# Will this change to a Trainium2 kernel pass its check?

The kernel runs 3 model parts in a row (starcoder3, gmlpb, pe) on the 8 cores of one Trainium2 chip. It is written with Tile and Bass and kept as a source tree under src/, which a build step joins into one file. The check builds it, runs it in the instruction-level simulator with the race detector on, and compares the outputs with a reference. The source before the change passes.

## The change

~~~diff
--- a/src/common/collect.py
+++ b/src/common/collect.py
@@ -2,8 +2,6 @@
     return k.mem["pick"][:, 128 - 16 * t : 128 - 16 * t + rows]
 def shifted(k, count, shift, rows):
     return k.mem["wide"][0:count, 128 - shift : 128 - shift + rows]
-def row_pick(k, row, rows):
-    return k.mem["ident"][:, row : row + 1].to_broadcast([128, rows])
 def add_parts(k, bank, received, rows, extra):
     psum = k.bank(bank)[0:rows, :]
     pairs = [(picker(k, t, rows), part) for t, part in enumerate(received)] + extra
--- a/src/common/setup.py
+++ b/src/common/setup.py
@@ -21,8 +21,6 @@
     with section(k, "matrices"):
         k.pool.memset(m["ones"][:], 1.0)
         k.pool.memset(m["vec_rows1"][:], 0.0)
-        for which in range(2):
-            k.pool.memset(m[f"sc_bias{which}"][:], 0.0)
         consts.half_turn(k, m["half_turn"][:])
         consts.causal_mask(k, m["causal"][:])
         consts.window_mask(k, m["window"][:])
--- a/src/gmlpb/layer.py
+++ b/src/gmlpb/layer.py
@@ -4,6 +4,7 @@
 from src.common.setup import turn_vectors
 from src.gmlpb import features, loads, positions, rows
 from src.gmlpb.config import ROWS, TILES
+from src.pe import layer as pe_layer
 from src.pe.config import SCALE
 def vectors(k):
     with section(k, "gm_vectors"):
@@ -41,6 +42,8 @@
         k.rest.send(meet, others)
         for one in outputs:
             one.send(meet)
+    if b:
+        pe_layer.loads_all(k)
     rows.collect(k, b, x, out)
 def run(k):
     m = k.mem
--- a/src/pe/layer.py
+++ b/src/pe/layer.py
@@ -19,7 +19,6 @@
         meet.gather_turned(m["pe_h"][:], m["pe_h_own"])
         k.rest.send(meet, range(4, 5))
         y1.send(meet)
-    loads_all(k)
     enter.tables(k)
     for one in (*before, y1):
         one.write()
--- a/src/starcoder3/down.py
+++ b/src/starcoder3/down.py
@@ -1,6 +1,5 @@
 from src.common.collect import add_parts, shifted
 from src.starcoder3.config import A, B, CHUNKS, COLS, P, ROWS, UP_BLOCKS
-from src.starcoder3.residual import bias
 def group(k, parts, t, j, ready=None):
     m, chunk = k.mem, A if t < B.first else B
     hid, at = m[f"sc_hid{chunk.name}"], P * (t - chunk.first)
@@ -17,7 +16,7 @@
     m, cols = k.mem, slice(0, 512)
     received = [m[f"sc_low_recv{t}"][:] for t in range(5)]
     residual = [(shifted(k, c.rows, 16 * c.first, ROWS), m[f"sc_x1{c.name}"][:, cols]) for c in CHUNKS]
-    psum, summed = add_parts(k, bank, received, ROWS, [bias(k, 1, 0, ROWS)] + residual)
+    psum, summed = add_parts(k, bank, received, ROWS, residual)
     k.DVE.wait(summed)
     return k.DVE.mark(k.dve.tensor_copy(m["sc_y0"][:], psum))
 def high_rows(k, chunk, j, banks, on_act):
@@ -25,7 +24,7 @@
     x1 = m[f"sc_x1{chunk.name}"]
     received = [m[f"sc_high_recv{t}"][:, 512 * (j - 1) : 512 * j] for t in chunk.tiles]
     residual = m["ident"][0:rows, 0:rows], x1[:, cols]
-    psum, summed = add_parts(k, bank, received, rows, [bias(k, 1, j, rows), residual])
+    psum, summed = add_parts(k, bank, received, rows, [residual])
     line, copy = (k.ACT, k.act.copy) if on_act else (k.DVE, k.dve.tensor_copy)
     line.wait(summed)
     point = line.mark(copy(x1[:, cols], psum))
--- a/src/starcoder3/kv.py
+++ b/src/starcoder3/kv.py
@@ -6,7 +6,7 @@
     m = k.mem
     with section(k, "sc_kv"):
         psum = k.bank(PSUM)[0:ROWS, :]
-        k.pe.matmul(psum, m["ones"][96:97, 0:ROWS], m["sc_bias0"][96:97, 0:512], start=True, stop=False)
+        k.pe.matmul(psum, m["ones"][0:1, 0:ROWS], m["sc_bias_kv"][:], start=True, stop=False)
         for kt, (g, i) in enumerate(group_of(GROUPS)):
             for which, name in enumerate("kv"):
                 w, out = m[f"sc_w{name}{kt // 6}"][:, kt % 6, :], psum[:, 256 * which : 256 * which + 256]
--- a/src/starcoder3/layer.py
+++ b/src/starcoder3/layer.py
@@ -10,9 +10,8 @@
 from src.starcoder3.config import A, B, COLS, TILES, UP_BLOCKS
 def first_loads(k):
     k.stream.send([loads.rows(k)])
-    k.side_stream.send([loads.affine(k), loads.vectors(k), loads.rotation(k), *loads.bias_rows(k)])
-    k.stream.send([load for g in range(4) for load in loads.w_kv(k, g)])
-    k.stream.send([loads.w_q(k, g) for g in range(4)] + loads.residual(k))
+    k.side_stream.send([loads.affine(k), loads.vectors(k), loads.rotation(k), loads.bias_kv(k)])
+    k.stream.send([load for g in range(4) for load in loads.w_kv(k, g)] + [loads.w_q(k, 0)])
 def other_vectors(k):
     name, dmas = k.vec.loads(1, gm_loads.vectors(k) + pe_loads.vectors(k))
     dmas += k.vec.own_loads(1, gm_loads.own_vectors(k), GM_BLOCKS, GM_OWN)
@@ -23,6 +22,8 @@
         ln1.affine(k)
         ln1.run(k)
         ln1.send(k, meet)
+        k.stream.hold(["sc_h0"])
+        k.stream.send([loads.w_q(k, g) for g in range(1, 4)] + loads.residual(k))
         ln1.vectors(k)
         ln1.tables(k)
         kv.run(k)
@@ -30,6 +31,8 @@
     k.stream.hold(["sc_h3"])
     k.stream.send([loads.w_o(k, h) for h in range(3)] + [loads.w_up(k, g) for g in range(4)])
     other_vectors(k)
+    for c in (A, B):
+        residual.add_bias(k, c, "b_o")
     q.run(k)
     k.stream.send([loads.w_down(k, b) for b in range(3)])
 def attention(k):
@@ -38,41 +41,44 @@
     with meeting(k, outs) as meet:
         woven.run("sc_att0", 10)
         attend.send(k, meet, [0, 1])
-        woven.run("sc_att1", 3)
-        attend.send(k, meet, [2])
+        woven.run("sc_att1", 2)
         def sum_piece(mixed, j):
             residual.piece_stats(k, A, j, residual.collect_piece(k, A, j, woven.banks))
         woven.extra = [lambda mixed, j=j: sum_piece(mixed, j) for j in range(COLS)]
         woven.run("sc_att2", 3)
+        residual.norm(k, A)
+        woven.run("sc_att3", 1)
         with section(k, "sc_turnA"):
-            n, scaled = residual.norm(k, A)
-            turns, parts = Ring([2, 3]), Parts(k, Ring([6, 7]), ("act",))
-            for j in range(COLS):
-                if j == 2:
-                    residual.turn(k, A, n, scaled, turns, (1,))
+            scaled = residual.scale(k, A)
+            turns, parts = Ring([1, 2, 3]), Parts(k, Ring([6, 7]), ("act",))
+            attend.project(k, parts, TILES - 1, 0)
+            residual.turn(k, A, scaled, turns)
+            for j in range(1, COLS):
                 attend.project(k, parts, TILES - 1, j)
             turns.over(k)
             parts.banks.over(k)
         meet.gather_turned(m["sc_h2A"][:], m["sc_h2A_own"])
-        attend.send(k, meet, [3, 4])
+        attend.send(k, meet, range(2, TILES))
+        residual.add_bias(k, A, "b_down")
         gm_layer.vectors(k)
         hidden_a(k)
         meet.gather_turned(m["sc_h2B"][:], m["sc_h2B_own"])
+        residual.add_bias(k, B, "b_down")
 def hidden_a(k):
     with section(k, "sc_upA0"):
         banks, sums = Ring([4, 5, 6, 7]), Ring([0, 1])
-        for b in range(2):
+        for b in range(3):
             up.block(k, A, b, banks)
         for j in range(COLS):
             residual.piece_stats(k, B, j, residual.collect_piece(k, B, j, sums))
-        for b in range(2, 4):
-            up.block(k, A, b, banks)
         banks.over(k)
         sums.over(k)
+    residual.norm(k, B)
     with section(k, "sc_upA1"):
-        turns, banks = Ring([2, 3]), Ring([4, 5, 6, 7])
-        n, scaled = residual.norm(k, B)
-        residual.turn(k, B, n, scaled, turns, (1,))
+        turns, banks = Ring([1, 2, 3]), Ring([4, 5, 6, 7])
+        scaled = residual.scale(k, B)
+        up.block(k, A, 3, banks)
+        residual.turn(k, B, scaled, turns)
         for b in range(4, UP_BLOCKS):
             up.block(k, A, b, banks)
         turns.over(k)
--- a/src/starcoder3/ln1.py
+++ b/src/starcoder3/ln1.py
@@ -5,16 +5,17 @@
 from src.starcoder3.config import GROUPS, KT, P, SCALE, TILES, TOKENS
 def run(k):
     m = k.mem
+    with section(k, "sc_stats"):
+        small = m["small"]
+        stats, mv = small[:, 0:36].rearrange("p (n s) -> p n s", s=6), small[:, 48:50]
+        row_stats(k, m["sc_x"][:], stats, mv)
     with section(k, "sc_ln1"):
-        x, n, small = m["sc_x"], m["sc_n"], m["small"]
-        mv = small[:, 48:50]
-        rstd = row_stats(k, x[:], small[:, 0:36].rearrange("p (n s) -> p n s", s=6), mv)
-        scaled = center_scale(k, n[:], x[:], mv, rstd, pieces=4)
-        banks, first = Ring(range(4)), 0
+        n, banks, first = m["sc_n"], Ring(range(4)), 0
+        scaled = center_scale(k, n[:], m["sc_x"][:], m["small"][:, 48:50], None, pieces=2)
         for g, blocks in enumerate(GROUPS):
             gain, bias = (lambda b: k.affine("g_a", b)), (lambda b: k.affine("b_a", b))
             own, view = m[f"sc_h_own{g}"], n[:].rearrange("r (p k) -> r k p", k=KT)
-            point = turn_rows(k, own, view, range(first, first + blocks), scaled, gain, bias, banks, on_act=g == 1)
+            point = turn_rows(k, own, view, range(first, first + blocks), scaled, gain, bias, banks, on_act=g in (1, 3))
             k.over(point, f"sc_h_own{g}")
             first += blocks
         banks.over(k)
--- a/src/starcoder3/loads.py
+++ b/src/starcoder3/loads.py
@@ -17,15 +17,9 @@
 def rotation(k):
     out = k.mem["sc_rot_raw"]
     return "sc_rot_raw", [(out[:, i], k.ins["starcoder3_" + n].rearrange("(p i) d -> p i d", p=P)) for i, n in enumerate(("cos", "sin"))]
-def bias_rows(k):
-    loads = []
-    for which, name in enumerate(("b_o", "b_down")):
-        out = k.mem[f"sc_bias{which}"]
-        loads.append((f"sc_bias{which}", [(out[0:96:32, :], k.ins["starcoder3_" + name].rearrange("(i f) -> i f", i=3))]))
-    for i, name in enumerate(("b_k", "b_v")):
-        row = k.ins["starcoder3_" + name][0:256].unsqueeze(0)
-        loads[0][1].append((k.mem["sc_bias0"][96:97, 256 * i : 256 * i + 256], row))
-    return loads
+def bias_kv(k):
+    out = k.mem["sc_bias_kv"]
+    return "sc_bias_kv", [(out[:, 256 * i : 256 * i + 256], k.ins["starcoder3_" + n][:].unsqueeze(0)) for i, n in enumerate(("b_k", "b_v"))]
 def w_kv(k, g):
     return [whole(k, f"sc_w{n}{g}", tiles(k.ins["starcoder3_w_" + n])[:, 6 * g : 6 * g + 6, :]) for n in "kv"]
 def w_q(k, g):
--- a/src/starcoder3/plan.py
+++ b/src/starcoder3/plan.py
@@ -9,8 +9,7 @@
     for i, c in enumerate(CHUNKS):
         at(f"sc_x1{c.name}", [c.rows, WIDTH], BF16, s + 6144 * i, ("start", "end"))
     s += 12288
-    at("sc_bias0", [128, 1024], BF16, s, ("start", "sc_collectA"))
-    at("sc_bias1", [128, 1024], BF16, s + 2048, ("start", "end"))
+    at("sc_bias_kv", [1, 512], BF16, s, ("start", "sc_kv"))
     places = {"bias0": s, "att": s + 4096, "mix": s + 16640, "h2own": s + 20480, "end": s + 24320}
     attention(at, places)
     at("sc_h2A_own", [128, KT, A.rows], BF16, places["h2own"], ("sc_collectA", "sc_upA"))
--- a/src/starcoder3/residual.py
+++ b/src/starcoder3/residual.py
@@ -1,15 +1,17 @@
-from src.common.collect import add_parts, row_pick
+from src.common.collect import add_parts
+from src.common.kern import OP
 from src.common.norm_rows import center_scale, inverse_root
+from src.common.order import section
 from src.common.spread import turn_rows
-from src.starcoder3.config import COLS, KT
-def bias(k, which, col, rows):
-    half = 512 * (col % 2)
-    return row_pick(k, 32 * (col // 2), rows), k.mem[f"sc_bias{which}"][:, half : half + 512]
+from src.starcoder3.config import KT, WIDTH
+def add_bias(k, chunk, name):
+    x1, row = k.mem[f"sc_x1{chunk.name}"], k.ins["starcoder3_" + name][:].unsqueeze(0)
+    k.pool.dma_start(out=x1[:], in_=row.to_broadcast([chunk.rows, WIDTH]), accum_op=OP.add, max_dma_last_dim=3072)
 def collect_piece(k, chunk, j, banks):
     m, rows, cols, bank = k.mem, chunk.rows, slice(512 * j, 512 * j + 512), banks.take(k.PE)
     x1 = m[f"sc_x1{chunk.name}"]
     received = [m[f"sc_recv{t}"][:, cols] for t in chunk.tiles]
-    psum, summed = add_parts(k, bank, received, rows, [bias(k, 0, j, rows), (m["ident"][0:rows, 0:rows], x1[:, cols])])
+    psum, summed = add_parts(k, bank, received, rows, [(m["ident"][0:rows, 0:rows], x1[:, cols])])
     k.ACT.wait(summed)
     point = k.ACT.mark(k.act.copy(x1[:, cols], psum))
     banks.free(point)
@@ -19,20 +21,20 @@
     k.DVE.wait(ready)
     return k.DVE.mark(k.dve.bn_stats(stats[0 : chunk.rows], x1[:, 512 * j : 512 * j + 512]))
 def norm(k, chunk):
-    m, small, rows = k.mem, k.mem["small"], chunk.rows
-    x1, n, mv = m[f"sc_x1{chunk.name}"], m[f"sc_n2{chunk.name}"], small[:, 50:52]
-    k.DVE.wait_own()
-    k.DVE.mark(k.dve.bn_aggr(mv[:rows, :], small[:rows, 0:36].rearrange("p (n s) -> p n s", s=6)))
-    k.DVE.wait_own()
-    rstd = inverse_root(k, mv[:rows, 1:2])
-    return n, center_scale(k, n[:], x1[:], mv, rstd, pieces=3)
-def turn(k, chunk, n, ready, banks, act_groups=()):
-    own, last = k.mem[f"sc_h2{chunk.name}_own"], {}
-    for g in range(3):
-        blocks = range(8 * g, 8 * g + 8)
-        gain, bias_ = (lambda b: k.affine("g_m", b)), (lambda b: k.affine("b_m", b))
-        piece = own[:, 8 * g : 8 * g + 8, :]
-        point = turn_rows(k, piece, n[:].rearrange("r (p k) -> r k p", k=KT), blocks, ready, gain, bias_, banks, g in act_groups)
+    rows, mv = chunk.rows, k.mem["small"][:, 50:52]
+    with section(k, f"sc_norm{chunk.name}"):
+        k.DVE.mark(k.dve.bn_aggr(mv[:rows, :], k.mem["small"][:rows, 0:36].rearrange("p (n s) -> p n s", s=6)))
+        k.DVE.wait_own()
+        inverse_root(k, mv[:rows, 1:2])
+def scale(k, chunk):
+    x1, n, mv = k.mem[f"sc_x1{chunk.name}"], k.mem[f"sc_n2{chunk.name}"], k.mem["small"][:, 50:52]
+    return center_scale(k, n[:], x1[:], mv, None, pieces=3)
+def turn(k, chunk, ready, banks):
+    own, n, last = k.mem[f"sc_h2{chunk.name}_own"], k.mem[f"sc_n2{chunk.name}"], {}
+    gain, bias = (lambda b: k.affine("g_m", b)), (lambda b: k.affine("b_m", b))
+    for g, (first, blocks) in enumerate(((0, 7), (7, 10), (17, 7))):
+        piece, view = own[:, first : first + blocks, :], n[:].rearrange("r (p k) -> r k p", k=KT)
+        point = turn_rows(k, piece, view, range(first, first + blocks), ready, gain, bias, banks, g == 1)
         last[point[0]] = point
     k.over(list(last.values()), f"sc_h2{chunk.name}_own")
 
~~~

## Review

The change moves the b_o and b_down biases from matmuls into accumulating DMAs on sc_x1A and sc_x1B, splits norm from scale, and moves loads. From the hunk of src/starcoder3/layer.py: which sections surround the calls of woven.run and residual.norm before the change?

~~~text
$ cat -n src/starcoder3/layer.py | sed -n '1,80p'
1	from src.common.exchange import meeting
2	from src.common.order import Ring, section
3	from src.common.parts import Parts
4	from src.gmlpb import layer as gm_layer
5	from src.gmlpb import loads as gm_loads
6	from src.gmlpb.config import BLOCKS as GM_BLOCKS
7	from src.gmlpb.config import OWN as GM_OWN
8	from src.pe import loads as pe_loads
9	from src.starcoder3 import attend, down, kv, ln1, loads, q, residual, up
10	from src.starcoder3.config import A, B, COLS, TILES, UP_BLOCKS
11	def first_loads(k):
12	    k.stream.send([loads.rows(k)])
13	    k.side_stream.send([loads.affine(k), loads.vectors(k), loads.rotation(k), *loads.bias_rows(k)])
14	    k.stream.send([load for g in range(4) for load in loads.w_kv(k, g)])
15	    k.stream.send([loads.w_q(k, g) for g in range(4)] + loads.residual(k))
16	def other_vectors(k):
17	    name, dmas = k.vec.loads(1, gm_loads.vectors(k) + pe_loads.vectors(k))
18	    dmas += k.vec.own_loads(1, gm_loads.own_vectors(k), GM_BLOCKS, GM_OWN)
19	    k.stream.send([(name, dmas)] + gm_loads.biases(k))
20	def queries(k):
21	    m = k.mem
22	    with meeting(k, [m[f"sc_h{g}"][:] for g in range(4)] + [m["sc_k_raw"][:], m["sc_v"][:]]) as meet:
23	        ln1.affine(k)
24	        ln1.run(k)
25	        ln1.send(k, meet)
26	        ln1.vectors(k)
27	        ln1.tables(k)
28	        kv.run(k)
29	        kv.send(k, meet)
30	    k.stream.hold(["sc_h3"])
31	    k.stream.send([loads.w_o(k, h) for h in range(3)] + [loads.w_up(k, g) for g in range(4)])
32	    other_vectors(k)
33	    q.run(k)
34	    k.stream.send([loads.w_down(k, b) for b in range(3)])
35	def attention(k):
36	    m, woven = k.mem, attend.Woven(k)
37	    outs = [m[f"sc_recv{t}"][:] for t in range(TILES)] + [m["sc_h2A"][:], m["sc_h2B"][:]]
38	    with meeting(k, outs) as meet:
39	        woven.run("sc_att0", 10)
40	        attend.send(k, meet, [0, 1])
41	        woven.run("sc_att1", 3)
42	        attend.send(k, meet, [2])
43	        def sum_piece(mixed, j):
44	            residual.piece_stats(k, A, j, residual.collect_piece(k, A, j, woven.banks))
45	        woven.extra = [lambda mixed, j=j: sum_piece(mixed, j) for j in range(COLS)]
46	        woven.run("sc_att2", 3)
47	        with section(k, "sc_turnA"):
48	            n, scaled = residual.norm(k, A)
49	            turns, parts = Ring([2, 3]), Parts(k, Ring([6, 7]), ("act",))
50	            for j in range(COLS):
51	                if j == 2:
52	                    residual.turn(k, A, n, scaled, turns, (1,))
53	                attend.project(k, parts, TILES - 1, j)
54	            turns.over(k)
55	            parts.banks.over(k)
56	        meet.gather_turned(m["sc_h2A"][:], m["sc_h2A_own"])
57	        attend.send(k, meet, [3, 4])
58	        gm_layer.vectors(k)
59	        hidden_a(k)
60	        meet.gather_turned(m["sc_h2B"][:], m["sc_h2B_own"])
61	def hidden_a(k):
62	    with section(k, "sc_upA0"):
63	        banks, sums = Ring([4, 5, 6, 7]), Ring([0, 1])
64	        for b in range(2):
65	            up.block(k, A, b, banks)
66	        for j in range(COLS):
67	            residual.piece_stats(k, B, j, residual.collect_piece(k, B, j, sums))
68	        for b in range(2, 4):
69	            up.block(k, A, b, banks)
70	        banks.over(k)
71	        sums.over(k)
72	    with section(k, "sc_upA1"):
73	        turns, banks = Ring([2, 3]), Ring([4, 5, 6, 7])
74	        n, scaled = residual.norm(k, B)
75	        residual.turn(k, B, n, scaled, turns, (1,))
76	        for b in range(4, UP_BLOCKS):
77	            up.block(k, A, b, banks)
78	        turns.over(k)
79	        banks.over(k)
80	    k.stream.hold(["sc_h2A"])
~~~

That shows sc_att2 collects chunk A after attend.send of tile 2, and the change sends tile 2 only after sc_turnA; small and sc_x1A carry state between sections. Next, from the calls attend.Woven, woven.run and attend.project: which pieces does each run weave, and which banks does it hold?

~~~text
$ cat -n src/starcoder3/attend.py | sed -n '1,75p'
1	from src.common.attention import Attention, Tile
2	from src.common.order import Ring
3	from src.common.parts import Parts
4	from src.common.weave import run as run_woven
5	from src.common.weave import weave
6	from src.starcoder3.config import COLS, HEADS, P, TILES, WINDOW_TILES
7	OUT = (4, 5)
8	def query_tile(k, t, head):
9	    m, first = k.mem, max(0, t - WINDOW_TILES + 1)
10	    n, bank = t - first + 1, OUT[t % 2]
11	    return Tile(
12	        query=lambda: m["sc_q"][:, head, P * t : P * t + P],
13	        keys=lambda: m["sc_kT"][:, P * first : P * t + P],
14	        masks=[(n - 1, "causal")] + ([(0, "window")] if n == WINDOW_TILES else []),
15	        value=lambda j: m["sc_v"][:, first + j, :],
16	        n=n,
17	        out=lambda: k.bank(bank)[:, P * head : P * head + P],
18	        bank=bank,
19	        last=head == HEADS - 1,
20	    )
21	def project(k, parts, t, j, ready=None):
22	    m, cols = k.mem, slice(512 * j, 512 * j + 512)
23	    pairs = [(m["sc_mix"][:, h, P * t : P * t + P], m[f"sc_wo{h}"][:, cols]) for h in range(HEADS)]
24	    parts.group(f"sc_part{t}", m[f"sc_part{t}"][:, cols], pairs, ready)
25	class Woven:
26	    def __init__(self, k):
27	        self.k, self.extra = k, []
28	        weights, turned = Ring([f"sc_p{i}" for i in range(3)]), Ring([f"sc_pT{i}" for i in range(3)])
29	        self.att = Attention(k, Ring([0, 1]), weights, turned, Ring([2, 3]), k.mem["small"])
30	        self.banks = Ring([6, 7])
31	        self.parts = Parts(k, self.banks)
32	        steps = [query_tile(k, t, head) for t in range(TILES) for head in range(HEADS)]
33	        self.it = weave(k, self.att, steps, HEADS, self.mixed_out, self.pieces)
34	    def pieces(self, i):
35	        late = i - HEADS - 1
36	        if late < 0:
37	            return []
38	        t, first = late // HEADS, 2 * (late % HEADS)
39	        work = [lambda mixed, j=j: project(self.k, self.parts, t, j, mixed[t]) for j in (first, first + 1)]
40	        return work + [self.extra.pop(0) for _ in range(min(2, len(self.extra)))]
41	    def mixed_out(self, t):
42	        psum = self.k.bank(OUT[t % 2])[:, 0 : P * HEADS].rearrange("q (h t) -> q h t", h=HEADS)
43	        return self.k.mem["sc_mix"][:, :, P * t : P * t + P], psum
44	    def run(self, name, iterations):
45	        run_woven(self.k, name, self.att, self.banks, iterations, self.it)
46	def send(k, meet, tiles):
47	    for t in tiles:
48	        meet.scatter_rows(k.mem[f"sc_recv{t}"][:], k.mem[f"sc_part{t}"][:])
49	assert COLS == 6
~~~

Pieces lag HEADS + 1 iterations and take two extras each, Attention takes k.mem small, rings 0-1 and 2-3, and OUT banks 4 and 5. From the imports run_woven and weave: in which order do attention steps and pieces fall inside a run?

~~~text
$ cat -n src/common/weave.py | sed -n '1,50p'
1	from src.common.order import section
2	def weave(k, att, steps, heads, mixed_out, pieces, act_turns=lambda i: i % 3 == 2):
3	    mixed = {}
4	    for i, tile in enumerate(steps + [None]):
5	        work = list(pieces(i))
6	        for following in ([steps[0]] if i == 0 else []) + steps[i + 1 : i + 2]:
7	            att.begin(following)
8	        if tile:
9	            att.middle(tile)
10	        for piece in work[: len(work) // 2]:
11	            piece(mixed)
12	        if tile:
13	            att.turn(tile, act_turns(i))
14	        for piece in work[len(work) // 2 :]:
15	            piece(mixed)
16	        if i:
17	            before = steps[i - 1]
18	            done = att.product(before)
19	            if before.last:
20	                u = (i - 1) // heads
21	                out, psum = mixed_out(u)
22	                k.ACT.wait(done)
23	                mixed[u] = att.out_credit[before.bank] = k.ACT.mark(k.act.copy(out, psum))
24	        yield i
25	    return mixed
26	def run(k, name, att, banks, iterations, it):
27	    with section(k, name):
28	        for _ in range(iterations):
29	            next(it)
30	        att.over()
31	        banks.over(k)
32	        for bank, point in att.out_credit.items():
33	            k.over(point, bank)
~~~

From the import list of src/starcoder3/attend.py line 1: with Attention taking k.mem small in line 29, which columns of small does an attention step read and write?

~~~text
$ cat -n src/common/attention.py | sed -n '1,75p'
1	from src.common.flip import flip
2	from src.common.softmax import exponent, scale_rows
3	class Tile:
4	    def __init__(self, query, keys, masks, value, n, out, bank, last):
5	        self.query, self.keys, self.masks, self.value, self.n = query, keys, masks, value, n
6	        self.out, self.bank, self.last = out, bank, last
7	class Attention:
8	    def __init__(self, k, scores, weights, turned, banks, small):
9	        self.k, self.scores, self.weights, self.turned, self.banks, self.small = k, scores, weights, turned, banks, small
10	        self.count, self.out_credit = 0, {}
11	    def begin(self, tile):
12	        k, width, keys = self.k, 128 * tile.n, tile.keys()
13	        scores = k.bank(self.scores.take(k.PE))[:, 0:width]
14	        view = scores if len(keys.shape) == 2 else scores.rearrange("q (t c p) -> q t c p", c=8, p=16)
15	        last = k.pe.matmul(view, tile.query(), keys, start=True, stop=not tile.masks)
16	        for i, (at, mask) in enumerate(tile.masks):
17	            cols = scores[:, 128 * at : 128 * at + 128]
18	            last = k.pe.matmul(cols, k.mem["ident"][:], k.mem[mask][:], start=False, stop=i == len(tile.masks) - 1)
19	        tile.slot, at = self.count % len(self.weights.buffers), 2 * (self.count % 8)
20	        self.count += 1
21	        top, tile.total = self.small[:, at : at + 1], lambda: self.small[:, at + 1 : at + 2]
22	        free = self.weights.credit[tile.slot]
23	        tile.exp = exponent(k, self.p(tile), scores, top, tile.total(), k.PE.mark(last), free)
24	        self.scores.free(tile.exp)
25	    def p(self, tile):
26	        return self.k.mem[self.weights.buffers[tile.slot]][:, 0 : 128 * tile.n]
27	    def middle(self, tile):
28	        tile.scaled = scale_rows(self.k, self.p(tile), tile.total(), tile.exp)
29	    def turn(self, tile, on_act):
30	        k, p = self.k, self.p(tile)
31	        bank = self.banks.take(k.PE)
32	        k.PE.wait(tile.scaled)
33	        blocks = [p[:, 128 * j : 128 * j + 128] for j in range(tile.n)]
34	        view, turned = flip(k, bank, blocks, k.mem["ident"][:], 128)
35	        self.weights.credit[tile.slot] = turned
36	        line, copy = (k.ACT, k.act.copy) if on_act else (k.DVE, k.dve.tensor_copy)
37	        tile.turned = self.turned.take(line)
38	        tile.turned_at = self.turned.at
39	        line.wait(turned)
40	        tile.ready = line.mark(copy(self.pT(tile), view))
41	        self.banks.free(tile.ready)
42	    def pT(self, tile):
43	        return self.k.mem[tile.turned][:, 0 : 128 * tile.n].rearrange("p (n w) -> p n w", w=128)
44	    def product(self, tile):
45	        k, pT = self.k, self.pT(tile)
46	        k.PE.wait(tile.ready, self.out_credit.get(tile.bank))
47	        for j in range(tile.n):
48	            last = k.pe.matmul(tile.out(), tile.value(j), pT[:, j, :], start=j == 0, stop=j == tile.n - 1)
49	        tile.done = k.PE.mark(last)
50	        self.turned.credit[tile.turned_at] = tile.done
51	        return tile.done
52	    def over(self):
53	        for ring in (self.scores, self.weights, self.turned, self.banks):
54	            ring.over(self.k)
~~~

Attention puts top and total of step i in small columns 2*(i%8) and 2*(i%8)+1; begin runs one iteration ahead and a run gives its extras after middle. Where in small does residual.piece_stats write, on which engine, after which wait, and does the column of total for a begun step lie there?

~~~text
$ cat -n src/starcoder3/residual.py | sed -n '1,45p'
1	from src.common.collect import add_parts, row_pick
2	from src.common.norm_rows import center_scale, inverse_root
3	from src.common.spread import turn_rows
4	from src.starcoder3.config import COLS, KT
5	def bias(k, which, col, rows):
6	    half = 512 * (col % 2)
7	    return row_pick(k, 32 * (col // 2), rows), k.mem[f"sc_bias{which}"][:, half : half + 512]
8	def collect_piece(k, chunk, j, banks):
9	    m, rows, cols, bank = k.mem, chunk.rows, slice(512 * j, 512 * j + 512), banks.take(k.PE)
10	    x1 = m[f"sc_x1{chunk.name}"]
11	    received = [m[f"sc_recv{t}"][:, cols] for t in chunk.tiles]
12	    psum, summed = add_parts(k, bank, received, rows, [bias(k, 0, j, rows), (m["ident"][0:rows, 0:rows], x1[:, cols])])
13	    k.ACT.wait(summed)
14	    point = k.ACT.mark(k.act.copy(x1[:, cols], psum))
15	    banks.free(point)
16	    return point
17	def piece_stats(k, chunk, j, ready):
18	    stats, x1 = k.mem["small"][:, 6 * j : 6 * j + 6], k.mem[f"sc_x1{chunk.name}"]
19	    k.DVE.wait(ready)
20	    return k.DVE.mark(k.dve.bn_stats(stats[0 : chunk.rows], x1[:, 512 * j : 512 * j + 512]))
21	def norm(k, chunk):
22	    m, small, rows = k.mem, k.mem["small"], chunk.rows
23	    x1, n, mv = m[f"sc_x1{chunk.name}"], m[f"sc_n2{chunk.name}"], small[:, 50:52]
24	    k.DVE.wait_own()
25	    k.DVE.mark(k.dve.bn_aggr(mv[:rows, :], small[:rows, 0:36].rearrange("p (n s) -> p n s", s=6)))
26	    k.DVE.wait_own()
27	    rstd = inverse_root(k, mv[:rows, 1:2])
28	    return n, center_scale(k, n[:], x1[:], mv, rstd, pieces=3)
29	def turn(k, chunk, n, ready, banks, act_groups=()):
30	    own, last = k.mem[f"sc_h2{chunk.name}_own"], {}
31	    for g in range(3):
32	        blocks = range(8 * g, 8 * g + 8)
33	        gain, bias_ = (lambda b: k.affine("g_m", b)), (lambda b: k.affine("b_m", b))
34	        piece = own[:, 8 * g : 8 * g + 8, :]
35	        point = turn_rows(k, piece, n[:].rearrange("r (p k) -> r k p", k=KT), blocks, ready, gain, bias_, banks, g in act_groups)
36	        last[point[0]] = point
37	    k.over(list(last.values()), f"sc_h2{chunk.name}_own")
~~~

From the attention side, through the import of exponent and scale_rows in src/common/attention.py line 2: which engine writes the top and total columns, which engine reads total in middle, and with what waits?

~~~text
$ cat -n src/common/softmax.py | sed -n '1,40p'
1	from src.common.kern import ACT, AX, OP
2	def exponent(k, out, scores, top, total, ready, free):
3	    k.DVE.wait(ready)
4	    peak = k.DVE.mark(k.dve.tensor_reduce(top, scores, AX.X, OP.max, negate=True))
5	    k.ACT.wait(peak, free)
6	    return k.ACT.mark(k.act.activation(out, scores, ACT.Exp, bias=top, scale=1.0, accum_out=total))
7	def scale_rows(k, out, total, ready):
8	    k.DVE.wait(ready)
9	    k.DVE.mark(k.dve.reciprocal(total, total))
10	    k.DVE.wait_own()
11	    return k.DVE.mark(k.dve.tensor_scalar(out, out, total, None, OP.mult))
~~~

Between them, src/starcoder3/attend.py line 6 and layer.py line 10 import A, B, HEADS, TILES and COLS; COLS gives the number of extras. What are HEADS and TILES, and which tiles and how many rows does chunk A hold, so that collect_piece of A reads which sc_recv tiles?

~~~text
$ grep -rnE . src/starcoder3/config.py
1:P = 128
2:TOKENS, WIDTH, HIDDEN, CORES = 640, 3072, 6144, 8
3:HEADS, DIM = 3, 128
4:SCALE = 0.088388348
5:KT = WIDTH // P
6:TILES, WINDOW_TILES = 5, 4
7:UP_BLOCKS = HIDDEN // CORES // P
8:GROUPS = (5, 5, 7, 7)
9:COLS = WIDTH // 512
10:ROWS = 16 * TILES
11:class Chunk:
12:    def __init__(self, name, first, n):
13:        self.name, self.first, self.n = name, first, n
14:        self.size, self.rows = P * n, 16 * n
15:        self.tiles = range(first, first + n)
16:        self.cols = slice(P * first, P * first + self.size)
17:        self.at = slice(first, first + n)
18:A, B = Chunk("A", 0, 2), Chunk("B", 2, 3)
19:CHUNKS = (A, B)
20:def group_of(groups):
21:    return [(g, i) for g, n in enumerate(groups) for i in range(n)]
~~~

Stats piece 1 writes small columns 6 to 11, and step 13, begun at i=12, has its total in column 11, which middle reads at i=13 on DVE. Chunk A holds tiles 0 and 1, so the late send of tile 2 blocks no collect of A. Do docs say whether the race detector flags two accesses of one engine without a wait?

~~~text
$ grep -rnE '[Rr]ace|same engine|same-engine|in order|program order|pipelin' docs
(library or docs, not printed)
~~~

The diff removes wait_own ahead of bn_aggr in residual.norm and opens a section there instead, and scale_rows waits on tile.exp. Where in src/common do section, take, wait, mark and wait_own stand?

~~~text
$ grep -rnE 'def (section|wait_own|wait|mark|over|take|free|hold|send|critical|pass_over)\b|tile_critical|wait_own|drain|barrier' src/common
src/common/kern.py:25:    def over(self, points, *names):
src/common/norm_rows.py:9:    dve.wait_own()
src/common/norm_rows.py:11:    dve.wait_own()
src/common/stream.py:6:    def hold(self, names):
src/common/stream.py:8:        with self.k.tc.tile_critical(name=f"{self.name}_hold{self.turn}", done=done):
src/common/stream.py:13:    def send(self, loads):
src/common/stream.py:16:        with self.k.tc.tile_critical(name=f"{self.name}_{self.turn}", done=done):
src/common/order.py:6:    def mark(self, instruction):
src/common/order.py:10:    def wait(self, *points):
src/common/order.py:16:    def wait_own(self):
src/common/order.py:21:    def take(self, writer):
src/common/order.py:26:    def free(self, points, at=None):
src/common/order.py:28:    def over(self, k):
src/common/order.py:33:def section(k, name):
src/common/order.py:38:    with k.tc.tile_critical(name=name, done=done):
src/common/setup.py:38:        k.ACT.wait_own()
src/common/root.py:6:    def send(self, meet):
src/common/consts.py:5:    k.POOL.wait_own()
src/common/consts.py:27:        k.POOL.wait_own()
src/common/rope.py:21:        k.DVE.wait_own()
src/common/attention.py:52:    def over(self):
src/common/softmax.py:10:    k.DVE.wait_own()
~~~

The grep points to src/common/order.py lines 6-38. Scale_rows has wait_own between its two DVE instructions, yet none stands between bn_stats of piece 1 and reciprocal of step 13. Does the library's race detector flag such a pair on one engine?

~~~text
$ grep -rnE 'class .*Rac|def .*race|race_detect|[Ss]ame[- ]engine.*(order|race|pipe|wait)|[Rr]ace detector' lib/concourse
(library or docs, not printed)
~~~

For the pair of DVE instructions, reciprocal of step 13 after bn_stats of piece 1, and for bn_aggr without its wait_own: what does wait do with points of its own engine?

~~~text
$ cat -n src/common/order.py | sed -n '1,60p'
1	from contextlib import contextmanager
2	class Line:
3	    def __init__(self, k, engine, name):
4	        self.k, self.engine, self.count = k, engine, 0
5	        self.sem = k.tc.alloc_semaphore(name)
6	    def mark(self, instruction):
7	        instruction.then_inc(self.sem, 1)
8	        self.count += 1
9	        return self, self.count, self.k.section_id
10	    def wait(self, *points):
11	        for point in points:
12	            if isinstance(point, list):
13	                self.wait(*point)
14	            elif point and point[2] == self.k.section_id:
15	                self.engine.wait_ge(point[0].sem, point[1])
16	    def wait_own(self):
17	        self.engine.wait_ge(self.sem, self.count)
18	class Ring:
19	    def __init__(self, buffers):
20	        self.buffers, self.credit, self.turn, self.at = list(buffers), [None] * len(buffers), 0, 0
21	    def take(self, writer):
22	        self.at = self.turn % len(self.buffers)
23	        self.turn += 1
24	        writer.wait(self.credit[self.at])
25	        return self.buffers[self.at]
26	    def free(self, points, at=None):
27	        self.credit[self.at if at is None else at] = points
28	    def over(self, k):
29	        for name, points in zip(self.buffers, self.credit):
30	            if points:
31	                k.over(points, name)
32	@contextmanager
33	def section(k, name):
34	    k.section_id += 1
35	    for line in k.lines:
36	        line.count = 0
37	    k.touched, k.listed, done = {}, {}, {}
38	    with k.tc.tile_critical(name=name, done=done):
39	        yield
40	        for name, tensor in k.touched.items():
41	            points = k.listed.get(name) or [(line, line.count) for line in k.lines if line.count]
42	            for point in points:
43	                done.setdefault((point[0].sem, point[1]), []).append(tensor[:])
44	        for line in k.lines:
45	            if line.count:
46	                done.setdefault((line.sem, line.count), [])
47	    k.touched = k.listed = None
~~~

The lib lines list lib/concourse/race_detector.pyi but show no rule. Line.wait drops points of other sections only; a point of the engine's own line in the same section gets a wait_ge too, and wait_own waits for the engine's own last mark. After the change iterations 12 and 13 lie in sc_att2, with neither kind of DVE self-wait between bn_stats of piece 1 and reciprocal of step 13. Does a docs line say that instructions of one engine in a critical section need a semaphore between them?

~~~text
$ grep -rnE '([Ss]ame|[Oo]ne|[Oo]wn|[Ss]ingle)[- ]engine.{0,120}(rac(e|y)|semaphore|overlap|pipeline|RAW|hazard)|[Rr]ace detect(or|ion).{0,120}(engine|order|semaphore|pipeline)|(RAW|read-after-write).{0,80}engine' docs
(library or docs, not printed)
~~~

A race in small between bn_stats of piece 1 and reciprocal of step 13 is likely, since no wait orders the pair. The accumulating DMAs, the earlier pe loads, the new hold and the shrunken bias tile stay open. What does the check report?

## Verdict

1. The change shortens sc_att1 from 3 iterations to 2 (10+2), so the extras start at i=12 instead of i=13.
2. Attention line 19 gives step i small columns 2*(i%8) and the next. piece_stats line 18 writes columns 6j to 6j+5, rows 0 to 31 for A.
3. Before: at i=13 pieces 0 and 1 wrote columns 0-11 after middle of step 13 had used column 11. Step 14 has columns 12-13, and pieces 2 and 3 (columns 12-23) came at i=14 after its middle.
4. Now: at i=12 begin of step 13 puts its total in column 11 (2*(13%8)+1), then piece 1 overwrites columns 6-11. At i=13 reciprocal of step 13 reads and rewrites column 11. Piece 2 likewise overwrites column 13 before step 14 uses it at i=14.
5. Between bn_stats and reciprocal, both DVE, scale_rows waits only on the ACT point of exp 13, which precedes bn_stats. wait_own comes after reciprocal. No wait orders the pair, so a data race is likely; otherwise values are wrong.
6. The late send of tile 2 is closed: A holds tiles 0 and 1. Norm's lost wait_own is replaced by a section, whose Tile ordering was not read.
7. Open and weighed lower: accumulating DMAs on sc_x1, pe loads_all moved, stream hold of sc_h0, sc_bias_kv placement.

Forecast: data race.

## The check

~~~text
tile_stack_starcoder3_gmlpb_pe.py: 51 modules, 1709 lines
E   concourse.bass_interp.WorkerRaceCondition: Worker process crashed during simulation: 1 (exit code 1), 2 (exit code 1), 3 (exit code 1), 4 (exit code 1), 5 (exit code 1), 6 (exit code 1), 7 (exit code 1), 8 (exit code 1)
E   Worker 1 raised bass_rust.RaceCondition: Single-core race (core 0)
E   READ(timed_kernel/small_106) without proper synchronization with prior op WRITE(timed_kernel/small_106) which is DVE instruction #108, but this READ is only synchronized with DVE instructions through #105.
E   Prior Instruction I-1400 : DVE BNStats wait:S[act_line]>=55 out=[dt.float32@timed_kernel/small_106_set+6:[[64, 32], [1, 6]]] in=[dt.bfloat16@timed_kernel/sc_x1A_149_set+512:[[3072, 32], [1, 512]]]  update:S[dve_line]++1 layer=timed_kernel
E   Current Instruction I-1415 : DVE Reciprocal wait:S[act_line]>=52 out=[dt.float32@timed_kernel/small_106_set+11:[[64, 128], [1, 1]]] in=[dt.float32@timed_kernel/small_106_set+11:[[64, 128], [1, 1]]]  update:S[dve_line]++1 layer=timed_kernel
E   Prior WRITE AP: PhysicalAccessPattern(ap=[[64, 32], [1, 6]], offset=6, dtype=dt.float32, dynamic_ap_info=None, memref='timed_kernel/small_106', memsetref='timed_kernel/small_106_set', shape_register=None, bass_ap=None)
E   Current READ AP: PhysicalAccessPattern(ap=[[64, 128], [1, 1]], offset=11, dtype=dt.float32, dynamic_ap_info=None, memref='timed_kernel/small_106', memsetref='timed_kernel/small_106_set', shape_register=None, bass_ap=None)
E   Shadow view of prior WRITE:756
E   Shadow view of current READ:579
E   Prior Instruction Traceback:
E     File "test_sim_stack_starcoder3_gmlpb_pe.py", line 1161, in test_tile_stack_starcoder3_gmlpb_pe
E       _rtest()
E     File "test_sim_stack_starcoder3_gmlpb_pe.py", line 867, in test_tile_stack_starcoder3_gmlpb_pe
E       _ret = tile_stack_starcoder3_gmlpb_pe_kernel(tc, ins, outs)
E     File "src/main.py:7, in tile_stack_starcoder3_gmlpb_pe_kernel
E       schedule__run(common_kern__Kern(tc, ins, outs))
E     File "src/schedule.py:17, in schedule__run
E       schedule__program(k)
E     File "src/schedule.py:25, in schedule__program
E       starcoder3_layer__attention(k)
E     File "src/starcoder3/layer.py:48, in starcoder3_layer__attention
E       woven.run("sc_att2", 3)
E     File "src/starcoder3/attend.py:45, in run
E       common_weave__run(self.k, name, self.att, self.banks, iterations, self.it)
E     File "src/common/weave.py:29, in common_weave__run
E       next(it)
E     File "src/common/weave.py:15, in common_weave__weave
E       piece(mixed)
E     File "src/starcoder3/layer.py:47, in <lambda>
E       woven.extra = [lambda mixed, j=j: sum_piece(mixed, j) for j in range(starcoder3_config__COLS)]
E     File "src/starcoder3/layer.py:46, in sum_piece
E       starcoder3_residual__piece_stats(k, starcoder3_config__A, j, starcoder3_residual__collect_piece(k, starcoder3_config__A, j, woven.banks))
E     File "src/starcoder3/residual.py:22, in starcoder3_residual__piece_stats
E       return k.DVE.mark(k.dve.bn_stats(stats[0 : chunk.rows], x1[:, 512 * j : 512 * j + 512]))
E   Current Instruction Traceback:
E     File "test_sim_stack_starcoder3_gmlpb_pe.py", line 1161, in test_tile_stack_starcoder3_gmlpb_pe
E       _rtest()
E     File "test_sim_stack_starcoder3_gmlpb_pe.py", line 867, in test_tile_stack_starcoder3_gmlpb_pe
E       _ret = tile_stack_starcoder3_gmlpb_pe_kernel(tc, ins, outs)
E     File "src/main.py:7, in tile_stack_starcoder3_gmlpb_pe_kernel
...
E     File "src/common/softmax.py:9, in common_softmax__scale_rows
E       k.DVE.mark(k.dve.reciprocal(total, total))
E   caused by RuntimeError: in instruction I-1415: OpDebugInfo(OpDebugInfoData { op_name: None, tensorizer_id: None, filename: Some("tile_stack_starcoder3_gmlpb_pe.py"), lineno: Some(705), bass_funcname: Some("common_softmax__scale_rows"), kernel_name: Some("test_tile_stack_starcoder3_gmlpb_pe:timed_kernel"), 
E   (The other workers' errors are in this exception's `raised`, and on stderr.)
1 failed
~~~

## Finding the cause

The race is the one forecast: I-1415 reciprocal on column 11 of small is synchronised with DVE through #105, while bn_stats I-1400 is #108, in sc_att2. The stats need columns apart from those of the steps 13 and 14. Which columns of small does each place in src use, and how wide is it?

~~~text
$ grep -rnE small src
src/starcoder3/attend.py:29:        self.att = Attention(k, Ring([0, 1]), weights, turned, Ring([2, 3]), k.mem["small"])
src/starcoder3/ln1.py:9:        small = m["small"]
src/starcoder3/ln1.py:10:        stats, mv = small[:, 0:36].rearrange("p (n s) -> p n s", s=6), small[:, 48:50]
src/starcoder3/ln1.py:14:        scaled = center_scale(k, n[:], m["sc_x"][:], m["small"][:, 48:50], None, pieces=2)
src/starcoder3/residual.py:20:    stats, x1 = k.mem["small"][:, 6 * j : 6 * j + 6], k.mem[f"sc_x1{chunk.name}"]
src/starcoder3/residual.py:24:    rows, mv = chunk.rows, k.mem["small"][:, 50:52]
src/starcoder3/residual.py:26:        k.DVE.mark(k.dve.bn_aggr(mv[:rows, :], k.mem["small"][:rows, 0:36].rearrange("p (n s) -> p n s", s=6)))
src/starcoder3/residual.py:30:    x1, n, mv = k.mem[f"sc_x1{chunk.name}"], k.mem[f"sc_n2{chunk.name}"], k.mem["small"][:, 50:52]
src/pe/owned.py:19:    m, small = k.mem, k.mem["small"]
src/pe/owned.py:20:    mv, last = small[:, 50:52], {}
src/pe/owned.py:21:    rstd = row_stats(k, m["pe_x4"][:], small[:, 12:24].rearrange("p (n s) -> p n s", s=6), mv, ready)
src/pe/enter.py:8:        small, y = m["small"], m["gm_y"][0:ROWS, :]
src/pe/enter.py:9:        mv = small[:, 48:50]
src/pe/enter.py:10:        rstd = row_stats(k, y, small[:, 0:6].rearrange("p (n s) -> p n s", s=6), mv)
src/pe/attend.py:23:    att, banks = Attention(k, Ring([0, 1]), weights, turned, Ring([2, 3]), m["small"]), Ring([6, 7])
src/common/setup.py:13:    at("small", [128, 64], F32, offset + 1024, ("start", "end"))
src/common/attention.py:8:    def __init__(self, k, scores, weights, turned, banks, small):
src/common/attention.py:9:        self.k, self.scores, self.weights, self.turned, self.banks, self.small = k, scores, weights, turned, banks, small
src/common/attention.py:21:        top, tile.total = self.small[:, at : at + 1], lambda: self.small[:, at + 1 : at + 2]
src/gmlpb/rows.py:10:        small, turns = m["small"], Ring([0])
src/gmlpb/rows.py:11:        mv = small[0:ROWS, 48:50]
src/gmlpb/rows.py:12:        rstd = row_stats(k, x(), small[0:ROWS, 0:6].rearrange("p (n s) -> p n s", s=6), mv)
src/gmlpb/plan.py:7:        slot, wide, small = RC + SLOT * b + 1024, RC + SLOT * (2 + b) + 1024, RC + SLOT * 4 + 1024
src/gmlpb/plan.py:14:        at(f"gm_c{b}0", [128, 512], BF16, small + 1024 * b, ("sc_upA", "gm_1"))
src/gmlpb/plan.py:15:        at(f"gm_rowsum{b}", [1, 512], BF16, small + 2048 + 1024 * b, ("sc_upA", "gm_1"))
src/gmlpb/features.py:35:        mv = m["small"][:, 0 : 2 * TILES].rearrange("p (t s) -> p t s", s=2)
~~~

Norm calls inverse_root on small column 51, and scale calls center_scale on columns 50 and 51. Do these functions in src/common/norm_rows.py use further columns of small?

~~~text
$ grep -rnE . src/common/norm_rows.py
1:from src.common.kern import OP
2:EPS = 1e-5
3:def row_stats(k, x, stats, mv, ready=None, eps=EPS):
4:    dve, (rows, width) = k.DVE, x.shape
5:    n = width // 512
6:    for i in range(n):
7:        dve.wait(ready[i] if ready else None)
8:        dve.mark(k.dve.bn_stats(stats[:rows, i, :], x[:, 512 * i : 512 * i + 512]))
9:    dve.wait_own()
10:    dve.mark(k.dve.bn_aggr(mv[:rows, :], stats[:rows, 0:n, :]))
11:    dve.wait_own()
12:    return inverse_root(k, mv[:rows, 1:2], eps)
13:def inverse_root(k, variance, eps=EPS):
14:    rows, cols = variance.shape
15:    k.POOL.wait(k.DVE.mark(k.dve.tensor_scalar(variance, variance, eps, None, OP.add)))
16:    return k.POOL.mark(k.pool.tensor_tensor(variance, variance, k.mem["minus_half"][:rows, :cols], OP.pow))
17:def center_scale(k, out, x, mv, ready, pieces=1):
18:    k.DVE.wait(ready)
19:    rows, width = x.shape
20:    n = width // pieces
21:    points = []
22:    for i in range(pieces):
23:        cols = slice(n * i, n * i + n)
24:        args = mv[:rows, 0:1], mv[:rows, 1:2], OP.subtract, OP.mult
25:        points.append(k.DVE.mark(k.dve.tensor_scalar(out[:, cols], x[:, cols], *args)))
26:    return points
~~~

Small is 64 columns wide; norm_rows uses no columns beyond stats and mv, and mv of residual lies in 50 and 51. Starcoder3 attention has 15 steps, so steps 8 to 14 use columns 0 to 13. This patch places the stats in columns 14 to 49. Does the check pass, or does it show another fault?

The message names reciprocal I-1415 (softmax.py line 9) reading column 11 of small, unordered with bn_stats I-1400 (residual.py line 22), which wrote columns 6 to 11. Woven.run("sc_att1", 2) instead of 3 starts the extras at i=12. There weave begins step 13, with its total in column 2*(13%8)+1 = 11, and then runs stats pieces 0 and 1 over columns 0 to 11. At i=13 reciprocal of step 13 reads that column with a wait only for ACT point 52, older than bn_stats, whose own wait is 55. Before the change, these pieces ran at i=13 after middle of step 13. A wait alone would leave wrong totals; step 14 in columns 12 and 13 would meet piece 2 likewise. Columns 14 to 49 are free of steps 8 to 14 and of residual's mv (columns 50 and 51).

~~~diff
--- a/src/starcoder3/residual.py
+++ b/src/starcoder3/residual.py
@@ -17,13 +17,13 @@
     banks.free(point)
     return point
 def piece_stats(k, chunk, j, ready):
-    stats, x1 = k.mem["small"][:, 6 * j : 6 * j + 6], k.mem[f"sc_x1{chunk.name}"]
+    stats, x1 = k.mem["small"][:, 14 + 6 * j : 20 + 6 * j], k.mem[f"sc_x1{chunk.name}"]
     k.DVE.wait(ready)
     return k.DVE.mark(k.dve.bn_stats(stats[0 : chunk.rows], x1[:, 512 * j : 512 * j + 512]))
 def norm(k, chunk):
     rows, mv = chunk.rows, k.mem["small"][:, 50:52]
     with section(k, f"sc_norm{chunk.name}"):
-        k.DVE.mark(k.dve.bn_aggr(mv[:rows, :], k.mem["small"][:rows, 0:36].rearrange("p (n s) -> p n s", s=6)))
+        k.DVE.mark(k.dve.bn_aggr(mv[:rows, :], k.mem["small"][:rows, 14:50].rearrange("p (n s) -> p n s", s=6)))
         k.DVE.wait_own()
         inverse_root(k, mv[:rows, 1:2])
 def scale(k, chunk):
~~~

The check likely passes: statistics of both chunks and the totals of steps 13 and 14 then share no column. The accumulating DMAs on sc_x1 and the earlier pe loads were not traced, so a later fault from one of them remains possible.

~~~text
tile_stack_starcoder3_gmlpb_pe.py: 51 modules, 1709 lines
Relative error of output 0 in the simulator: 5.283e-03
Relative error of output 1 in the simulator: 7.853e-03
Relative error of output 2 in the simulator: 8.304e-03
1 passed
~~~

The fix was run again with one part left out at a time (lines of the changed kernel):
- src/starcoder3/residual.py:20: needed; without it: E   concourse.bass_interp.WorkerRaceCondition: Worker process crashed during simulation: 1 (exit code 1), 2 (exit code 1), 3 (exit code 1), 4 (exit code 1), 5 (exit code 1), 6 (exit code 1), 7 (exit c
- src/starcoder3/residual.py:26: needed; without it: E   concourse.bass_interp.WorkerFailure: Worker process crashed during simulation: 1 (exit code 1), 2 (exit code 1), 3 (exit code 1), 4 (exit code 1), 5 (exit code 1), 6 (exit code 1), 7 (exit code 1)

## Why

In src/starcoder3/layer.py the change cut sc_att1 from three iterations to two, so the extra pieces began at i=12. There, begin of step 13 assigned its total to column 11 of small, and stats piece 1 (bn_stats, residual.py line 22) then wrote columns 6 to 11. At i=13, reciprocal (softmax.py line 9) read column 11, synchronized with DVE only through #105, while bn_stats was #108; the check raised RaceCondition. With the stats in columns 14 to 49 the check passed; without the line 20 edit, WorkerRaceCondition came back. The runs do not isolate wrong totals.

Across these versions, the check failed when a stats piece overwrote a begun step's total in small before its reciprocal, and held when that piece came after that step's middle or when both the stats pieces and bn_aggr used columns 14 to 49.

Read before the verdict: src/starcoder3/layer.py:1-80, src/starcoder3/attend.py:1-75, src/common/weave.py:1-50, src/common/attention.py:1-75, src/starcoder3/residual.py:1-45, src/common/softmax.py:1-40, src/common/order.py:1-60.
